# Will this change to a Trainium2 kernel pass its check?

The kernel runs 4 model parts in a row (aimv2, gmlpb, mamba370, rnnt) on the 8 cores of one Trainium2 chip. It is written with Tile and Bass and kept as a source tree under src/, which a build step joins into one file. The check builds it, runs it in the instruction-level simulator with the race detector on, and compares the outputs with a reference. The source before the change passes.

## The change

~~~diff
--- a/src/aimv2/attention.py
+++ b/src/aimv2/attention.py
@@ -105,7 +105,7 @@
         columns = vectors.turn(k, k.bank[1:3])
         lane, c = turned[2]
         lane.hold(nc.tensor, c)
-        warm(k, k.bank[3], 7)
+        warm(k, k.bank[3], 5)
         finished(k, "goff", *added[2:])
         finished(k, ["wsum", "wdiag", "prow"], (k.pe, counts[3]))
         finished(k, "wposT", *turned[2:])
--- a/src/aimv2/dense.py
+++ b/src/aimv2/dense.py
@@ -8,7 +8,7 @@
 from src.gmlpb.loads import constants
 from src.gmlpb.position import Turn, pad
 from src.mamba370 import weights
-ISSUE = {1: "down01", 2: "win1", 4: "win2", 5: "win0"}
+ISSUE = {1: "down01", 2: "win1", 4: "win2", 5: "down11"}
 def dense(k):
     nc = k.nc
     with section(k, "aimv2_dense"):
@@ -47,37 +47,33 @@
         k.act(nc.scalar.activation(k["hf"][:], k["spread"][:, vectors.A_LOG], ACT.Exp))
         copied[0].hold(nc.tensor, copied[1])
         k.dve.hold(nc.tensor, ready[-2])
-        pieces = [(k.bank[0], slice(0, 384)), (k.bank[4], slice(384, 512))]
+        pieces = [(k.bank[6], slice(0, 384)), (k.bank[4], slice(384, 512))]
         counts = [first_sums(k, 0, bank, cols=cols, late=(gate_up.GROUPS[-1][0], ready[-1])) for bank, cols in pieces]
-        sums = gate_up.later(k, 0, (k.bank[1], k.bank[2]))
-        ready = dense_in.norm_in(k, [(lambda i=i, p=p: first_out(k, 0, *p, counts[i]), p[1]) for i, p in enumerate(pieces)], k.bank[4])
-        k.stream.issue("down10")
-        nc.scalar.preload_act_table_set(GELU)
-        left = gate_up.later_out(k, 0, (k.bank[1], k.bank[2]), sums)
         k.io[0].hold(nc.tensor, rows)
         k.io[0].hold(nc.vector, rows)
-        done = dense_in.second_half(k, ready, [k.bank[b] for b in (0, 4, 1)], left)
+        seconds = [k.bank[b] for b in (5, 7, 0)]
+        dense_in.open_second(k, seconds)
+        ready = dense_in.norm_in(k, [(lambda i=i, p=p: first_out(k, 0, *p, counts[i]), p[1]) for i, p in enumerate(pieces)], k.bank[4])
+        nc.scalar.preload_act_table_set(GELU)
+        done = dense_in.second_half(k, ready, seconds)
         nc.scalar.preload_act_table_set(LN_EXP)
         c = dense_in.norm_second(k, done)
         ready = dense_in.rstd_second(k, c)
         send = dense_in.scale_second(k, ready)
         finished(k, "gvn", (k.dve, send))
         nc.scalar.preload_act_table_set(GELU)
-        banks = [k.bank[b] for b in (3, 6, 7)]
-        k.act.hold(nc.tensor, done[0])
+        banks = [k.bank[b] for b in (3, 1, 2)]
         counts = dense_in.first_half(k, banks)
-        k.pe.hold(nc.sync, counts[-1])
-        k.stream.issue("down11")
-        k.act.hold(nc.tensor, done[2])
-        turn.tiles(k.bank[0:2], 2)
-        sums = gate_up.later(k, 1, (k.bank[2], k.bank[4]))
-        dense_in.gelu_first(k, counts, banks)
-        gelued = k.act.n
+        k.act.hold(nc.tensor, done[1])
+        turn.tiles(seconds[0:2], 2)
+        sums = gate_up.later(k, 0, (k.bank[6], k.bank[4]))
+        gelued = list(dense_in.gelu_first(k, counts, banks))
         for _ in range(2):
             turned = turn.copy(nc.vector, k.dve)
-        end = gate_up.later_out(k, 1, (k.bank[2], k.bank[4]), sums)
+        end = gate_up.later_out(k, 0, (k.bank[6], k.bank[4]), sums)
         finished(k, "wposT", turned)
-        finished(k, ["bank0", "bank1"], turned)
-        finished(k, "bank2", (k.dve, end))
-        finished(k, "bank3", (k.act, gelued))
+        for b, c in zip((0, 3, 1, 2), [done[2], *gelued]):
+            finished(k, f"bank{b}", (k.act, c))
+        finished(k, ["bank4", "bank6"], (k.dve, end))
+        finished(k, ["bank5", "bank7"], turned)
 
--- a/src/aimv2/gate_up.py
+++ b/src/aimv2/gate_up.py
@@ -1,10 +1,10 @@
 from src.common.dims import ABC, ACT, ALU, D, OWN
 from src.common.lanes import Ring
 AHEAD = [(0, 3), (3, 3)]
-WHOLE = [(6, 2)]
-PART = [(8, 5), (13, 5), (18, 4)]
+WHOLE = [(6, 2), (8, 2), (10, 2)]
+PART = [(12, 5), (17, 5)]
 GROUPS = AHEAD + WHOLE + PART
-LATER = [(8, 4), (12, 5), (17, 5)]
+LATER = PART
 FIRST, LAST, ALL = (0, ABC), (ABC, D), (0, OWN)
 def _weight(k, which, f):
     if f < 20:
@@ -57,8 +57,8 @@
     sg_read = {}
     for g, (f0, cnt) in enumerate(GROUPS):
         pair = banks.take(nc.tensor)
-        tokens, width = (FIRST, OWN) if g < 2 else (ALL, OWN) if g < 3 else (FIRST, ABC)
-        read = _sums(k, pair, (f0, cnt), tokens, width, g < 3)
+        tokens, width = (FIRST, OWN) if g < 2 else (ALL, OWN) if g < 5 else (FIRST, ABC)
+        read = _sums(k, pair, (f0, cnt), tokens, width, g < 5)
         sg = k[f"sg{g % 2}"][:].rearrange("p i t -> p (i t)")[:, 0:width * cnt].rearrange("p (i t) -> p i t", t=width)
         view = [p[:, 0:width * cnt].rearrange("p (i t) -> p i t", t=width) for p in pair]
         k.pe.hold(nc.scalar, read[0])
--- a/src/aimv2/project.py
+++ b/src/aimv2/project.py
@@ -39,8 +39,9 @@
         view, c = flip(k, bank, k["h2_1"][:], 128, 4)
         k.pe.hold(nc.vector, c)
         gain = column(k, "aimv2_g_m", 8)
-        for t in range(8):
-            last = nc.vector.tensor_scalar(k["h2T"][:, t, ABC:ABC + D], view[:, t % 4, D * (t // 4):D * (t // 4) + D], gain[:, t:t + 1], None, ALU.mult)
+        for n in range(2):
+            tiles = slice(4 * n, 4 * n + 4)
+            last = nc.vector.tensor_tensor(k["h2T"][:, tiles, ABC:ABC + D], view[:, :, D * n:D * n + D], gain[:, tiles].unsqueeze(2).to_broadcast([128, 4, D]), ALU.mult)
         return k.dve, k.dve(last)
     def root(self):
         k, nc, dve, st = self.k, self.k.nc, self.k.dve, self.k["stats2"]
@@ -58,9 +59,11 @@
             k.dve.hold(nc.tensor, self.scaled[n])
             view, c = flip(k, banks[n], k["h2_0"][:, 512 * n:512 * n + 512], ABC, 4)
             k.pe.hold(engine, c)
-            for t in range(4):
-                to, g = k["h2T"][:, 4 * n + t, 0:ABC], gain[:, 4 * n + t:4 * n + t + 1]
-                last = engine.activation(to, view[:, t], ACT.Copy, scale=g) if engine is nc.scalar else engine.tensor_scalar(to, view[:, t], g, None, ALU.mult)
+            if engine is nc.vector:
+                last = engine.tensor_tensor(k["h2T"][:, 4:8, 0:ABC], view, gain[:, 4:8].unsqueeze(2).to_broadcast([128, 4, ABC]), ALU.mult)
+            else:
+                for t in range(4):
+                    last = engine.activation(k["h2T"][:, t, 0:ABC], view[:, t], ACT.Copy, scale=gain[:, t:t + 1])
             out.append((lane, lane(last)))
         return out
 
--- a/src/gmlpb/dense_in.py
+++ b/src/gmlpb/dense_in.py
@@ -19,20 +19,20 @@
     dve.hold(nc.tensor, c)
     view, c = flip(k, bank, xn[:], ABC, 4)
     return flip_out(k, k["ghT"][:], view, c, column(k, "gmlpb_g_a0", 8))
-def second_half(k, ready, banks, free):
+def open_second(k, banks):
+    for j in range(3):
+        k.nc.tensor.matmul(banks[j][0:ABC, :], k["ones"][32:33, 0:ABC], k["brow"][32:33, 512 * j:512 * j + 512], start=True, stop=False)
+def second_half(k, ready, banks):
     nc, pe, act = k.nc, k.pe, k.act
     done = []
     for j in range(3):
         ps = banks[j]
         (name, c0, n), = _weight(k, HALF + 512 * j, 512)
         k.stream.ready(nc.tensor, name)
-        if j == 2:
-            k.dve.hold(nc.tensor, free)
         for kt in range(4):
             k.dve.hold(nc.tensor, ready - 3 + kt)
-            nc.tensor.matmul(ps[0:ABC, :], k["ghT"][:, kt, :], k[name][:, kt, c0:c0 + n], start=kt == 0, stop=False)
-        c = pe(nc.tensor.matmul(ps[0:ABC, :], k["ones"][32:33, 0:ABC], k["brow"][32:33, 512 * j:512 * j + 512], start=False, stop=True))
-        pe.hold(nc.scalar, c)
+            last = nc.tensor.matmul(ps[0:ABC, :], k["ghT"][:, kt, :], k[name][:, kt, c0:c0 + n], start=False, stop=kt == 3)
+        pe.hold(nc.scalar, pe(last))
         done.append(act(nc.scalar.activation(k["gv"][:, 512 * j:512 * j + 512], ps[0:ABC, :], ACT.Gelu_apprx_tanh)))
     return done
 def norm_second(k, done):
@@ -65,5 +65,5 @@
         k.pe.hold(k.nc.scalar, counts[g])
         for i in range(cnt):
             last = k.nc.scalar.activation(k["uT"][:, u0 + i, :], banks[g][:, ABC * i:ABC * i + ABC], ACT.Gelu_apprx_tanh, bias=k["ucols"][:, u0 + i:u0 + i + 1])
-        k.act(last)
+        yield k.act(last)
 
--- a/src/gmlpb/dense_out.py
+++ b/src/gmlpb/dense_out.py
@@ -1,9 +1,10 @@
 from src.aimv2 import gate_up
-from src.aimv2.down import first_out, release, rest_out, rest_sums
+from src.aimv2.down import first_out
 from src.common.dims import ABC, ALU, LN_EXP
-from src.common.pe import Feed, warm
+from src.common.pe import warm
 from src.common.section import behind, finished, section
 from src.mamba370.own import norm_in, turned
+from src.rnnt import drive, loop
 def dense_out(k):
     nc, pe, dve = k.nc, k.pe, k.dve
     with section(k, "gmlpb_out"):
@@ -26,14 +27,14 @@
             for t in range(4 * g, 4 * g + 4):
                 mm = nc.tensor.matmul(k.bank[5][0:ABC, :], prod[:, t, :], k[f"wout{t // 6}"][:, t % 6, :], start=False, stop=t == 11)
         c = pe(mm)
-        multiplied = gate_up.later_mul(k, 2, k.bank[0:2])
+        multiplied = gate_up.later_mul(k, 1, (k.bank[0], k.bank[3]))
         finished(k, "hid", (dve, multiplied))
         for h in range(2):
             k.stream.release(f"wout{h}", pe, c)
         pe.hold(nc.vector, c)
         added = dve(nc.vector.tensor_tensor(y[:], k.bank[5][0:ABC, :], k["y0_0"][:, 0:512], ALU.add))
         finished(k, "y1", (dve, added))
-        k.first.take(8)
+        k.first.take(9)
         sent = norm_in(k, added, k.bank[6])
         finished(k, "send4", (dve, sent))
         dve.hold(nc.tensor, multiplied)
@@ -41,15 +42,12 @@
         finished(k, "y1T", (k.act, copied))
         k.first.drain()
         summed = pe.n
-        rest = Feed(rest_sums(k, k.bank[0], 0, 8))
-        rest.drain()
         first_out(k, 1, k.bank[7], count=summed)
-        summed = pe.n
-        release(k, 0)
+        state = loop.first(k, k.bank[3])
+        drive.bias_columns(k)
         last = warm(k, k.bank[4], 1, 64)
         k.pool(nc.gpsimd.memset(k["pre"][:, :, 0:4], 0.0))
-        rest_out(k, k.bank[0], summed, "x1_1")
-        finished(k, ["bank0", "bank1", "bank5", "bank6", "bank7"], (pe, summed), (dve, dve.n), (k.act, copied))
+        finished(k, ["bank0", "bank1", "bank3", "bank5", "bank6", "bank7"], (pe, summed), (dve, dve.n), (k.act, copied))
         finished(k, "bank4", (pe, last))
         behind(k)
 
--- a/src/gmlpb/spatial.py
+++ b/src/gmlpb/spatial.py
@@ -5,6 +5,7 @@
 from src.common.section import behind, finished, section
 from src.gmlpb.config import parts
 from src.mamba370.weights import tap_diagonals
+BANKS = (0, 3, 1, 2)
 def spatial(k):
     nc, pe = k.nc, k.pe
     with section(k, "gmlpb_spatial"):
@@ -12,7 +13,7 @@
         copied, started = [], False
         for q in range(2):
             for th in range(2):
-                ps = k.bank[2 * q + th]
+                ps = k.bank[BANKS[2 * q + th]]
                 for c in range(8):
                     for rows, cols in parts(q):
                         mm = nc.tensor.matmul(ps[rows, 0:384], recv[:, c, cols], wposT[:, c, 384 * th:384 * th + 384], start=c == 0, stop=c == 7)
@@ -25,15 +26,16 @@
                 copied.append((k.dve, k.dve(nc.vector.scalar_tensor_tensor(k[f"send3_{q}"][:, 4 * th:4 * th + 4, :], out, k["ucols"][:, 12 + q:13 + q], off, ALU.mult, ALU.add))))
         for q in range(2):
             finished(k, f"send3_{q}", copied[2 * q + 1])
-        for b in range(2, 4):
-            finished(k, f"bank{b}", copied[b])
+        for i in range(2, 4):
+            finished(k, f"bank{BANKS[i]}", copied[i])
         behind(k)
         k.dve.hold(nc.vector)
         tap_diagonals(k)
         k.dve.hold(nc.tensor, copied[1][1])
-        sums = gate_up.later(k, 2, k.bank[0:2])
-        gate_up.later_tanh(k, 2, k.bank[0], sums[0])
+        pair = (k.bank[0], k.bank[3])
+        sums = gate_up.later(k, 1, pair)
+        gate_up.later_tanh(k, 1, pair[0], sums[0])
         k.first = Feed(first_pieces(k, 1, k.bank[7]))
-        k.first.take(4)
+        k.first.take(3)
         finished(k, "bank7", (pe, sums[1]))
 
--- a/src/mamba370/partial.py
+++ b/src/mamba370/partial.py
@@ -14,13 +14,12 @@
         for f in range(2):
             last = g.tensor_scalar(k["mwos"][:, f], k["mwos"][:, f], column(k, "own_g_o", 2)[:, f:f + 1], None, ALU.mult)
         self.s.mark("wo", k.pool, last)
-    def product(self, t):
+    def product(self, t, f):
         k, s, nc = self.k, self.s, self.k.nc
         number, reader = BANKS[t]
         s.need(nc.tensor, "wo", reader)
-        for f in range(2):
-            s.need(nc.tensor, f"F{f}")
-            last = nc.tensor.matmul(k.bank[number][:], k["mwos"][:, f, 128 * t:128 * t + 128], k[f"send5_{f}"][:].rearrange("p c l -> p (c l)"), start=f == 0, stop=f == 1)
+        s.need(nc.tensor, f"F{f}")
+        last = nc.tensor.matmul(k.bank[number][:], k["mwos"][:, f, 128 * t:128 * t + 128], k[f"send5_{f}"][:].rearrange("p c l -> p (c l)"), start=f == 0, stop=f == 1)
         s.mark(f"Y{t}", k.pe, last)
     def out(self, t, engine, lane):
         k, s = self.k, self.s
--- a/src/mamba370/sequence.py
+++ b/src/mamba370/sequence.py
@@ -1,6 +1,5 @@
 from src.common.dims import LN_EXP
 from src.common.lanes import Steps
-from src.common.pe import warm
 from src.common.section import behind, finished, section
 from src.mamba370 import link, steps
 from src.mamba370.mix import Mix
@@ -87,12 +86,12 @@
         mix.finish(0)
         nc.scalar.preload_act_table_set(LN_EXP)
         mix.join(3)
-        s.need(nc.tensor, "behind")
-        warm(k, bank[0], 4)
+        for t in range(4):
+            part.product(t, 0)
         mix.product(3)
         mix.finish(1)
         for t in range(4):
-            part.product(t)
+            part.product(t, 1)
             part.out(t, *(act if t % 2 else dve))
         for b, name in ((1, "Uz1"), (4, "F1"), (5, "X2"), (6, "X3")):
             finished(k, f"bank{b}", s.at[name])
--- a/src/rnnt/drive.py
+++ b/src/rnnt/drive.py
@@ -4,8 +4,7 @@
 GATES = (("r", 0, 4), ("n", 2, 5), ("z", 1, 6))
 def sums(k, bank):
     return k.bank[bank][:, 0:4 * A].rearrange("p (t a) -> p t a", t=4)
-def biases(k, ready):
-    k.dve.hold(k.nc.tensor, ready)
+def biases(k):
     for _, gate, bank in GATES:
         mm(k, sums(k, bank), k["ident"][:], k["rbias"][:, 4 * gate:4 * gate + 4].unsqueeze(2).to_broadcast([128, 4, A]), True)
 def bias_columns(k):
--- a/src/rnnt/last.py
+++ b/src/rnnt/last.py
@@ -5,14 +5,12 @@
 from src.mamba370 import own
 from src.rnnt import drive, loop, mlp
 LOADS = {0: "rup0", 2: "rup1", 4: "rdn0", 6: "rdn1"}
+REST = (2, 1, 1, 1, 1, 1, 1, 2, 0, 1)
 def last(k):
     nc = k.nc
     with section(k, "last"):
-        nc.scalar.preload_act_table_set(LN_EXP)
-        drive.bias_columns(k)
-        state = loop.first(k, k.bank[5])
-        drive.biases(k, state)
-        first_n = loop.early(k, state)
+        drive.biases(k)
+        first_n = loop.early(k)
         padded = k.pool(nc.gpsimd.memset(k["trC"][:], 0.0))
         gained = own.gained(k)
         product = Feed(own.w_out(k, gained, k.bank[2]))
@@ -23,7 +21,7 @@
         ready = own.add(k, scale, k.bank[2], k.pe.n, "y2T0")
         driven = drive.drive(k, ready)
         k.pool.hold(nc.vector, padded)
-        at, rest = {}, Feed(rest_sums(k, k.bank[0], 8, 22))
+        at, rest = {}, Feed(rest_sums(k, k.bank[0], 0, 22))
         def between(i):
             if i in LOADS:
                 k.pe.hold(nc.sync)
@@ -32,11 +30,10 @@
                 at["rows"] = own.rows(k, at.get("second", ready), k.bank[2], f"y2T{i // 4}")
             if i in (1, 2):
                 at["sums"] = own.add_up(k, i - 1, k.bank[3])
-            if i:
-                rest.take(1)
-            if i == 7:
+            rest.take(REST[i])
+            if i == 9:
                 at["rest"] = k.pe.n
-                release(k, 1, 2)
+                release(k, 0, 1, 2)
             if i == 8:
                 mlp.early(k, k.dve.n)
             if i == 9:
@@ -46,7 +43,7 @@
                 own.rows_out(k, at["rows"], k.bank[2], i // 4)
             if i == 2:
                 at["second"] = own.add(k, scale, k.bank[3], at["sums"], "y2T1")
-            if i == 7:
+            if i == 9:
                 rest_out(k, k.bank[0], at["rest"], "y0_1")
         end = loop.loop(k, driven, first_n, between, after)
         nc.scalar.preload_act_table_set(LN_EXP)
--- a/src/rnnt/loop.py
+++ b/src/rnnt/loop.py
@@ -21,8 +21,7 @@
     k.pe.hold(nc.vector, c)
     dve(nc.vector.tensor_copy(k["h0T"][:], view))
     return dve(nc.vector.tensor_copy(k["state0"][:], view))
-def early(k, ready):
-    k.dve.hold(k.nc.tensor, ready)
+def early(k):
     k.stream.ready(k.nc.tensor, "rback0", "rback1")
     return {bank: _back(k, bank, gate, k["h0T"], 0) for bank, gate in BACK}[N]
 def loop(k, driven, first_n, between, after):
--- a/src/rnnt/plan.py
+++ b/src/rnnt/plan.py
@@ -3,9 +3,9 @@
 from src.common.dims import BF16, F32, SEQ
 from src.rnnt.config import DIM
 PLAN = {
-    "rbias": (W + 44160, [128, 12], BF16),
-    "h0T": (W + 44192, [128, 4, SEQ], BF16),
-    **{n: (W + 44256 + 96 * i, [128, 4, SEQ], F32) for i, n in enumerate(("state0", "state1", "rg", "zg", "ng", "rn", "rn2", "gap", "part"))},
+    "rbias": (W + 46464, [128, 12], BF16),
+    "h0T": (W + 46496, [128, 4, SEQ], BF16),
+    **{n: (W + 46560 + 96 * i, [128, 4, SEQ], F32) for i, n in enumerate(("state0", "state1", "rg", "zg", "ng", "rn", "rn2", "gap", "part"))},
     "trC": (W + 53536, [128, 4, 64], BF16),
     "bmd": (CONST + 1664, [128, DIM], BF16),
     "x3": (W + 54048, [128, 4, 64], F32),
--- a/src/schedule.py
+++ b/src/schedule.py
@@ -21,7 +21,7 @@
         10, 11,
         0, 13, 12,
         2, 7, 1, 14,
-        10, 3, 4, 8, 0]
+        10, 3, 13, 12, 0]
 def run(k):
     attention(k)
     turn = "R e S t -> S e R t"
~~~

## Review

The diff changes banks, weight groups and the calls that issue down10, down11 and win0. The first question is where streams are issued, made ready and released over src, and which names the ISSUE tables hold, since the diff drops the call for down10 and moves down11 to the table of src/aimv2/dense.py.

~~~text
$ grep -rnE 'down[01]|ISSUE|win0|stream\.(issue|ready|release)|def (issue|ready|release)' src
src/aimv2/down.py:10:        k.stream.ready(nc.tensor, f"down{n}{f // 8}")
src/aimv2/down.py:28:            k.stream.ready(nc.tensor, f"down{n}{f // 8}")
src/aimv2/down.py:34:def release(k, *pieces):
src/aimv2/down.py:37:            k.stream.release(f"down{n}{j}", k.pe, k.pe.n)
src/aimv2/project.py:12:            k.stream.ready(nc.tensor, f"wo{h // 4}")
src/aimv2/project.py:28:                k.stream.release(f"wo{j}", k.pe, c)
src/aimv2/dense.py:11:ISSUE = {1: "down01", 2: "win1", 4: "win2", 5: "win0"}
src/aimv2/dense.py:16:        k.stream.issue("wout0")
src/aimv2/dense.py:23:        k.stream.issue("wpg")
src/aimv2/dense.py:39:            if g in ISSUE:
src/aimv2/dense.py:40:                k.stream.issue(ISSUE[g])
src/aimv2/dense.py:54:        k.stream.issue("down10")
src/aimv2/dense.py:70:        k.stream.issue("down11")
src/aimv2/attention.py:43:        k.stream.issue("gate4")
src/aimv2/attention.py:96:        k.stream.issue("gu5")
src/aimv2/gate_up.py:20:            k.stream.ready(k.nc.tensor, name)
src/aimv2/gate_up.py:28:                k.stream.release(f"{m}{f // 4}", k.pe, k.pe.n)
src/aimv2/gate_up.py:30:                k.stream.release("gu5", k.pe, k.pe.n)
src/common/stream.py:25:    def issue(self, upto):
src/common/stream.py:34:    def ready(self, engine, *names):
src/common/stream.py:38:    def release(self, name, lane, count, last=True):
src/gmlpb/dense_in.py:28:        k.stream.ready(nc.tensor, name)
src/gmlpb/dense_in.py:53:            k.stream.ready(nc.tensor, *[name for name, *_ in pieces])
src/gmlpb/dense_in.py:61:        k.stream.release(f"win{j}", pe, pe.n)
src/gmlpb/dense_out.py:13:        k.stream.ready(nc.tensor, "wout0", "wout1")
src/gmlpb/dense_out.py:25:                k.stream.issue("down12")
src/gmlpb/dense_out.py:32:            k.stream.release(f"wout{h}", pe, c)
src/gmlpb/offset.py:6:    k.stream.ready(nc.scalar, name)
src/gmlpb/offset.py:18:        k.stream.release(f"wp{h}", k.pool, c)
src/gmlpb/position.py:8:        k.stream.ready(g, name)
src/gmlpb/position.py:14:            k.stream.release(name, k.pool, c)
src/gmlpb/spatial.py:22:                        k.stream.issue("wout1")
src/mamba370/partial.py:13:        k.stream.ready(g, "mwos")
src/mamba370/sequence.py:19:        k.stream.issue("rin1")
src/mamba370/sequence.py:71:        k.stream.release("wf", k.pe, k.pe.n)
src/mamba370/sequence.py:108:        k.stream.release("mwos", *s.at["Y3"])
src/mamba370/own.py:36:    k.stream.ready(k.nc.tensor, "mwo0", "mwo1")
src/mamba370/own.py:47:        k.stream.release(f"mwo{h}", k.pe, k.pe.n)
src/mamba370/weights.py:11:    k.stream.ready(nc.vector, name)
src/mamba370/weights.py:19:    k.stream.release(name, dve, dve(last), last=part > 0)
(48 lines in all)
~~~

The grep showed dense.py lines 11, 54 and 70 as the issue points that change, and gate_up.py lines 28 and 30 as releases. This read asks what dense.py does around `if g in ISSUE`, which banks and holds surround the moved calls, and which engine counts were held.

~~~text
$ cat -n src/aimv2/dense.py | sed -n '1,80p'
1	from src.aimv2 import gate_up
2	from src.aimv2.down import first_out, first_sums
3	from src.aimv2.project import Own
4	from src.common import vectors
5	from src.common.dims import ACT, GELU, LN_EXP, SILU
6	from src.common.section import finished, section
7	from src.gmlpb import dense_in
8	from src.gmlpb.loads import constants
9	from src.gmlpb.position import Turn, pad
10	from src.mamba370 import weights
11	ISSUE = {1: "down01", 2: "win1", 4: "win2", 5: "win0"}
12	def dense(k):
13	    nc = k.nc
14	    with section(k, "aimv2_dense"):
15	        own, turn = Own(k), Turn(k)
16	        k.stream.issue("wout0")
17	        rows = constants(k, k.io[0])
18	        own.last_sums()
19	        own.sums(0)
20	        own.last_root()
21	        c = own.sums(1)
22	        k.pe.hold(nc.sync, c)
23	        k.stream.issue("wpg")
24	        ready = [own.last_turn(k.bank[6])]
25	        own.root()
26	        turn.tiles(k.bank[4:6], 0)
27	        for lane, c in ready:
28	            lane.hold(nc.tensor, c)
29	        gate_up.ahead(k, 0, (k.bank[0], k.bank[1]))
30	        ready += own.turn((k.bank[7], k.bank[6]))
31	        gate_up.ahead(k, 1, (k.bank[2], k.bank[3]))
32	        k.stream.take(nc.vector)
33	        nc.scalar.preload_act_table_set(SILU)
34	        for _ in range(2):
35	            copied = turn.copy(nc.scalar, k.act)
36	        def behind(g):
37	            if g == 0:
38	                pad(k, nc.vector, k.dve, "wposT")
39	            if g in ISSUE:
40	                k.stream.issue(ISSUE[g])
41	            if g == 1:
42	                weights.halves(k)
43	            if 2 <= g <= 4:
44	                weights.fold(k, g - 2)
45	        ready = gate_up.gate_up(k, ready, behind)
46	        nc.scalar.preload_act_table_set(LN_EXP)
47	        k.act(nc.scalar.activation(k["hf"][:], k["spread"][:, vectors.A_LOG], ACT.Exp))
48	        copied[0].hold(nc.tensor, copied[1])
49	        k.dve.hold(nc.tensor, ready[-2])
50	        pieces = [(k.bank[0], slice(0, 384)), (k.bank[4], slice(384, 512))]
51	        counts = [first_sums(k, 0, bank, cols=cols, late=(gate_up.GROUPS[-1][0], ready[-1])) for bank, cols in pieces]
52	        sums = gate_up.later(k, 0, (k.bank[1], k.bank[2]))
53	        ready = dense_in.norm_in(k, [(lambda i=i, p=p: first_out(k, 0, *p, counts[i]), p[1]) for i, p in enumerate(pieces)], k.bank[4])
54	        k.stream.issue("down10")
55	        nc.scalar.preload_act_table_set(GELU)
56	        left = gate_up.later_out(k, 0, (k.bank[1], k.bank[2]), sums)
57	        k.io[0].hold(nc.tensor, rows)
58	        k.io[0].hold(nc.vector, rows)
59	        done = dense_in.second_half(k, ready, [k.bank[b] for b in (0, 4, 1)], left)
60	        nc.scalar.preload_act_table_set(LN_EXP)
61	        c = dense_in.norm_second(k, done)
62	        ready = dense_in.rstd_second(k, c)
63	        send = dense_in.scale_second(k, ready)
64	        finished(k, "gvn", (k.dve, send))
65	        nc.scalar.preload_act_table_set(GELU)
66	        banks = [k.bank[b] for b in (3, 6, 7)]
67	        k.act.hold(nc.tensor, done[0])
68	        counts = dense_in.first_half(k, banks)
69	        k.pe.hold(nc.sync, counts[-1])
70	        k.stream.issue("down11")
71	        k.act.hold(nc.tensor, done[2])
72	        turn.tiles(k.bank[0:2], 2)
73	        sums = gate_up.later(k, 1, (k.bank[2], k.bank[4]))
74	        dense_in.gelu_first(k, counts, banks)
75	        gelued = k.act.n
76	        for _ in range(2):
77	            turned = turn.copy(nc.vector, k.dve)
78	        end = gate_up.later_out(k, 1, (k.bank[2], k.bank[4]), sums)
79	        finished(k, "wposT", turned)
80	        finished(k, ["bank0", "bank1"], turned)
~~~

The diff rewrites GROUPS and LATER, and gate_up calls banks.take for each group. This read of gate_up.py asks how groups, weights, releases, sg tiles, the hidden tile and the later functions are ordered.

~~~text
$ cat -n src/aimv2/gate_up.py | sed -n '1,80p'
1	from src.common.dims import ABC, ACT, ALU, D, OWN
2	from src.common.lanes import Ring
3	AHEAD = [(0, 3), (3, 3)]
4	WHOLE = [(6, 2)]
5	PART = [(8, 5), (13, 5), (18, 4)]
6	GROUPS = AHEAD + WHOLE + PART
7	LATER = [(8, 4), (12, 5), (17, 5)]
8	FIRST, LAST, ALL = (0, ABC), (ABC, D), (0, OWN)
9	def _weight(k, which, f):
10	    if f < 20:
11	        name = f"{('gate', 'up')[which]}{f // 4}"
12	        return name, k[name][:, :, 128 * (f % 4):128 * (f % 4) + 128]
13	    return "gu5", k["gu5"][:, which, :, 128 * (f - 20):128 * (f - 20) + 128]
14	def _sums(k, pair, tiles, tokens, width, free=True):
15	    (f0, cnt), (t0, n) = tiles, tokens
16	    for f in range(f0, f0 + cnt):
17	        counts = []
18	        for which in range(2):
19	            name, w = _weight(k, which, f)
20	            k.stream.ready(k.nc.tensor, name)
21	            at = width * (f - f0) + (t0 if width == OWN else 0)
22	            for kt in range(8):
23	                last = k.nc.tensor.matmul(pair[which][:, at:at + n], w[:, kt, :], k["h2T"][:, kt, t0:t0 + n], start=kt == 0, stop=kt == 7)
24	            if f == f0 + cnt - 1 or f % 4 == 3:
25	                counts.append(k.pe(last))
26	        if free and (f % 4 == 3 or f == 21):
27	            for m in ("gate", "up") if f < 20 else ():
28	                k.stream.release(f"{m}{f // 4}", k.pe, k.pe.n)
29	            if f == 21:
30	                k.stream.release("gu5", k.pe, k.pe.n)
31	    return counts
32	def ahead(k, g, pair):
33	    _sums(k, pair, AHEAD[g], LAST, OWN, False)
34	def later(k, g, pair):
35	    return _sums(k, pair, LATER[g], LAST, D)
36	def _tokens(g, bank):
37	    return bank[:, 0:D * LATER[g][1]].rearrange("p (i t) -> p i t", t=D)
38	def later_tanh(k, g, bank, count):
39	    k.pe.hold(k.nc.scalar, count)
40	    k.dve.hold(k.nc.scalar)
41	    return k.act(k.nc.scalar.activation(k["dth"][:, 0:LATER[g][1]], _tokens(g, bank), ACT.Tanh, scale=0.5))
42	def later_mul(k, g, pair, count=0):
43	    nc, (f0, cnt) = k.nc, LATER[g]
44	    part = k["dpart"][:, 0:cnt]
45	    k.dve(nc.vector.scalar_tensor_tensor(part, k["dth"][:, 0:cnt], 1.0, _tokens(g, pair[0]), ALU.add, ALU.mult))
46	    k.pe.hold(nc.vector, count)
47	    k.dve.hold(nc.vector)
48	    return k.dve(nc.vector.scalar_tensor_tensor(k["hid"][:, f0:f0 + cnt, ABC:OWN], part, 0.5, _tokens(g, pair[1]), ALU.mult, ALU.mult))
49	def later_out(k, g, pair, counts):
50	    k.act.hold(k.nc.vector, later_tanh(k, g, pair[0], counts[0]))
51	    return later_mul(k, g, pair, counts[1])
52	def gate_up(k, ready, behind):
53	    nc, act, dve, hid = k.nc, k.act, k.dve, k["hid"]
54	    banks = Ring([(k.bank[2 * i], k.bank[2 * i + 1]) for i in range(2)])
55	    for lane, c in ready:
56	        lane.hold(nc.tensor, c)
57	    sg_read = {}
58	    for g, (f0, cnt) in enumerate(GROUPS):
59	        pair = banks.take(nc.tensor)
60	        tokens, width = (FIRST, OWN) if g < 2 else (ALL, OWN) if g < 3 else (FIRST, ABC)
61	        read = _sums(k, pair, (f0, cnt), tokens, width, g < 3)
62	        sg = k[f"sg{g % 2}"][:].rearrange("p i t -> p (i t)")[:, 0:width * cnt].rearrange("p (i t) -> p i t", t=width)
63	        view = [p[:, 0:width * cnt].rearrange("p (i t) -> p i t", t=width) for p in pair]
64	        k.pe.hold(nc.scalar, read[0])
65	        if g >= 2:
66	            dve.hold(nc.scalar, sg_read[g - 2])
67	        c = act(nc.scalar.activation(sg, view[0], ACT.Silu))
68	        act.hold(nc.vector, c)
69	        k.pe.hold(nc.vector, read[1])
70	        sg_read[g] = dve(nc.vector.tensor_tensor(hid[:, f0:f0 + cnt, 0:width], sg, view[1], ALU.mult))
71	        banks.give((act, c), (dve, sg_read[g]))
72	        behind(g)
73	    return [sg_read[g] for g in range(len(GROUPS))]
~~~

The code around the diff calls banks.take, k.act.hold and pe.hold, and gate_up imports Ring from src/common/lanes.py. This read asks what hold, call and take do.

~~~text
$ cat -n src/common/lanes.py | sed -n '1,80p'
1	class Lane:
2	    def __init__(self, tc, name):
3	        self.sem, self.n, self.seen = tc.alloc_semaphore(name), 0, {}
4	    def restart(self):
5	        self.n, self.seen = 0, {}
6	    def __call__(self, inst, by=1):
7	        inst.then_inc(self.sem, by)
8	        self.n += by
9	        return self.n
10	    def dma(self, inst):
11	        return self(inst, 16)
12	    def hold(self, engine, count=None):
13	        count = self.n if count is None else count
14	        if count > self.seen.get(engine.engine, 0):
15	            engine.wait_ge(self.sem, count)
16	            self.seen[engine.engine] = count
17	class Ring:
18	    def __init__(self, items):
19	        self.items, self.turn = list(items), -1
20	        self.credit = [None] * len(self.items)
21	    def take(self, *engines):
22	        self.turn += 1
23	        credit = self.credit[self.turn % len(self.items)]
24	        for lane, count in credit or ():
25	            for engine in engines:
26	                lane.hold(engine, count)
27	        return self.items[self.turn % len(self.items)]
28	    def give(self, *credit):
29	        self.credit[self.turn % len(self.items)] = credit
30	class Steps:
31	    def __init__(self, k):
32	        self.k, self.at, self.reader = k, {}, {}
33	    def need(self, engine, *names):
34	        for name in names:
35	            lane, count = self.at[name]
36	            lane.hold(engine, count)
37	    def mark(self, name, lane, inst):
38	        self.at[name] = (lane, lane(inst))
39	    def take(self, engine, buffer, reader):
40	        if buffer in self.reader:
41	            self.need(engine, self.reader[buffer])
42	        self.reader[buffer] = reader
~~~

The grep pointed to down.py lines 10 and 28, where the down pieces are made ready, and line 37, where they are released. This read asks which hidden columns first_pieces and rest_sums read and what guards the banks they write.

~~~text
$ cat -n src/aimv2/down.py | sed -n '1,60p'
1	from src.common.dims import ABC, ALU, D
2	from src.common.pe import Feed
3	from src.common.section import finished
4	TILES = 22
5	def first_pieces(k, n, bank, lo=0, hi=TILES, cols=slice(0, 512), late=(TILES, 0)):
6	    nc = k.nc
7	    for f in range(lo, hi):
8	        if f == late[0]:
9	            k.dve.hold(nc.tensor, late[1])
10	        k.stream.ready(nc.tensor, f"down{n}{f // 8}")
11	        last = nc.tensor.matmul(bank[0:ABC, cols], k["hid"][:, f, 0:ABC], k[f"down{n}{f // 8}"][:, f % 8, cols], start=f == lo, stop=f == hi - 1)
12	        if f == hi - 1:
13	            k.pe(last)
14	        yield
15	def first_sums(k, *args, **kwargs):
16	    Feed(first_pieces(k, *args, **kwargs)).drain()
17	    return k.pe.n
18	def first_out(k, n, bank, cols=slice(0, 512), count=None):
19	    k.pe.hold(k.nc.vector, count)
20	    place = slice(512 * n + cols.start, 512 * n + cols.stop)
21	    c = k.dve(k.nc.vector.tensor_tensor(k["y0_0"][:, place], bank[0:ABC, cols], k["x1_0"][:, place], ALU.add))
22	    finished(k, "y0_0", (k.dve, c))
23	    return c
24	def rest_sums(k, bank, lo, hi):
25	    nc = k.nc
26	    for f in range(lo, hi):
27	        for n in range(2):
28	            k.stream.ready(nc.tensor, f"down{n}{f // 8}")
29	            last = nc.tensor.matmul(bank[D * n:D * n + D, :], k["hid"][:, f, ABC:ABC + D], k[f"down{n}{f // 8}"][:, f % 8, :], start=f == lo, stop=f == hi - 1)
30	        if f == hi - 1:
31	            k.pe(last)
32	        if f % 2:
33	            yield
34	def release(k, *pieces):
35	    for j in pieces:
36	        for n in range(2):
37	            k.stream.release(f"down{n}{j}", k.pe, k.pe.n)
38	def rest_out(k, bank, count, name):
39	    k.pe.hold(k.nc.vector, count)
40	    finished(k, name, (k.dve, k.dve(k.nc.vector.tensor_tensor(k[name][:], bank[:], k["x1_1"][:], ALU.add))))
~~~

GROUPS in gate_up.py and the Ring put the last two groups before the change on banks 0, 1 and then 2, 3, and dense.py lines 49 to 51 hold sg_read of the last two groups. down.py line 37 shows release of both halves, and the diff moves release of piece 0 to the last section. This read of src/common/stream.py asks how issue, ready and release order weights and slots.

~~~text
$ cat -n src/common/stream.py | sed -n '1,75p'
1	from src.common.arena import RING, SLOT, SLOTS
2	from src.common.lanes import Lane
3	from src.common.section import finished
4	class Stream:
5	    def __init__(self, k, loads, slots):
6	        self.k, self.loads, self.next = k, loads, 0
7	        self.lane = [Lane(k.tc, f"slot{s}") for s in range(SLOTS + 1)]
8	        self.slot = {load[0]: s for load, s in zip(loads, slots, strict=True)}
9	        self.holder, self.freed = {}, set()
10	        self.credit, self.arrival = {}, {}
11	        k.lanes += self.lane
12	        k.loose |= set(self.lane)
13	    def restart(self):
14	        self.credit, self.arrival = {}, {}
15	    def take(self, engine):
16	        name, shape, _ = self.loads[self.next]
17	        s = self.slot[name]
18	        old = self.holder.get(s)
19	        assert old is None or old in self.freed, f"{name} would overwrite {old}, which is still in use"
20	        for lane, count in self.credit.pop(s, ()):
21	            lane.hold(engine, count)
22	        self.holder[s] = name
23	        self.next += 1
24	        return self.k.place(name, RING + SLOT * s, shape)
25	    def issue(self, upto):
26	        k = self.k
27	        while upto not in self.holder.values() or self.holder[self.slot[upto]] != upto:
28	            name, _, parts = self.loads[self.next]
29	            t, lane = self.take(k.nc.sync), self.lane[self.slot[name]]
30	            for where, src in parts(k):
31	                lane.dma(k.nc.sync.dma_start(out=t[where], in_=src))
32	            self.arrival[name] = lane.n
33	            finished(k, name, (lane, lane.n))
34	    def ready(self, engine, *names):
35	        for name in names:
36	            if name in self.arrival:
37	                self.lane[self.slot[name]].hold(engine, self.arrival[name])
38	    def release(self, name, lane, count, last=True):
39	        s = self.slot[name]
40	        arrived = [(self.lane[s], self.arrival[name])] if name in self.arrival else []
41	        finished(self.k, name, *arrived, (lane, count))
42	        if last:
43	            self.credit[s] = ((lane, count),)
44	            self.freed.add(name)
~~~

The earlier lines did not show placement or order of the weights. This search asks for addresses relative to W and the order list of the stream, and where the tiles moved in src/rnnt/plan.py lie.

~~~text
$ grep -rnE '\bW \+|^W =|^[A-Z_]+ = .*W|Slot|slots|"(wp|win|rback|rin|rup|mwo)[a-z0-9]*"|f"(down|win|gate|up|rup|rin)' src
src/aimv2/down.py:10:        k.stream.ready(nc.tensor, f"down{n}{f // 8}")
src/aimv2/down.py:11:        last = nc.tensor.matmul(bank[0:ABC, cols], k["hid"][:, f, 0:ABC], k[f"down{n}{f // 8}"][:, f % 8, cols], start=f == lo, stop=f == hi - 1)
src/aimv2/down.py:28:            k.stream.ready(nc.tensor, f"down{n}{f // 8}")
src/aimv2/down.py:29:            last = nc.tensor.matmul(bank[D * n:D * n + D, :], k["hid"][:, f, ABC:ABC + D], k[f"down{n}{f // 8}"][:, f % 8, :], start=f == lo, stop=f == hi - 1)
src/aimv2/down.py:37:            k.stream.release(f"down{n}{j}", k.pe, k.pe.n)
src/aimv2/plan.py:8:    "wqkv": (W + 20480, [128, 3, 8, 128], BF16),
src/aimv2/plan.py:9:    "qT": (W + 26624, [128, T], BF16),
src/aimv2/plan.py:10:    "kT": (W + 29184, [128, T], BF16),
src/aimv2/plan.py:11:    "v": (W + 31744, [128, 10, 132], BF16),
src/aimv2/plan.py:12:    "garows": (W + 34400, [128, 8], BF16),
src/aimv2/plan.py:13:    "ga": (W + 34400 + 256, [128, 8], F32),
src/aimv2/plan.py:14:    "stats1": (W + 34688, [128, 2, 16], F32),
src/aimv2/plan.py:15:    "junk": (W + 34816, [128, DIM], BF16),
src/aimv2/plan.py:16:    "squares": (W + 31744, [128, DIM], BF16),
src/aimv2/plan.py:17:    **{f"xn{i}": (W + 36864 + 2048 * i, [128, DIM], BF16) for i in range(XN)},
src/aimv2/plan.py:18:    **{f"xt{i}": (W + 45056 + 2048 * i, [128, DIM], BF16) for i in range(TILES)},
src/aimv2/plan.py:19:    **{f"pT{i}": (W + 38912 + 1024 * i, [128, 512], BF16) for i in range(PT)},
src/aimv2/plan.py:20:    "diag": (W + 47104, [128, 4, 128], BF16),
src/aimv2/plan.py:21:    "nmb0": (W + 48128, [128, 512], BF16),
src/aimv2/plan.py:22:    "nmb1": (W + 49152, [128, 512], BF16),
src/aimv2/plan.py:23:    "mixn": (W + 50176, [128, 4, 128], BF16),
src/aimv2/plan.py:28:    "rinv": (CONST + 5440, [128, 12], F32),
src/aimv2/plan.py:32:    "x1_1": (W + 4096, [128, 512], F32),
src/aimv2/plan.py:33:    "h2_0": (W + 6144, [ABC, DIM], BF16),
src/aimv2/plan.py:34:    "h2_1": (W + 8192, [128, 512], BF16),
src/aimv2/plan.py:35:    "h2T": (W + 9216, [128, 8, OWN], BF16),
src/aimv2/plan.py:36:    "y0_0": (W + 12352, [ABC, DIM], BF16),
src/aimv2/plan.py:37:    "y0_1": (W + 14400, [128, 512], BF16),
src/aimv2/plan.py:38:    "stats2": (W + 15424, [128, 16], F32),
src/aimv2/plan.py:39:    "hid": (W + 32768, [128, 22, OWN], BF16),
src/aimv2/plan.py:40:    "sg0": (W + 39808, [128, 3, OWN], BF16),
src/aimv2/plan.py:41:    "sg1": (W + 40768, [128, 3, OWN], BF16),
src/aimv2/plan.py:42:    "dth": (W + 15488, [128, 5, D], BF16),
src/aimv2/plan.py:43:    "dpart": (W + 39808, [128, 5, D], F32),
src/aimv2/plan.py:44:    "xo_0": (W + 59136, [ABC, DIM], BF16),
src/aimv2/plan.py:45:    "xo_1": (W + 61184, [128, 512], BF16),
src/aimv2/dense.py:11:ISSUE = {1: "down01", 2: "win1", 4: "win2", 5: "win0"}
src/aimv2/dense.py:23:        k.stream.issue("wpg")
src/aimv2/attention.py:15:FRONT = ("SQ0", "SQ1", "RT0", "SC0", "RT1", "T0", "SC1", "T1", "D0", "SQ2", "Wk", "D1", "RT2", "SC2", "k0a", "SQ3", "T2", "Wq", "RT3", "Ek0a",
src/aimv2/loads.py:14:DOWN = [[(f"down{n}{j}", [128, 8, 512], _down(n, j, cnt)) for j, cnt in enumerate((8, 8, 6))] for n in range(2)]
(132 lines in all)
~~~

stream.py lines 15 to 24 show a slot is taken only after its former weight is freed, with the wait on the engine given to take (sync in issue, line 29); plan lines show hid at W + 32768 and sg0 at W + 39808. The placement of the moved rnnt tiles is not yet settled. Which tiles of src start near W + 46464 to W + 47424?

~~~text
$ grep -rnE 'W \+ (3[6-9]|4[0-9]|5[0-4])[0-9]{3}|^PLAN|\* i\b.*\[|^(XN|TILES|PT|ABC|D|OWN|W|RING|SLOT|SLOTS|SEQ|CONST)\b.*=' src
src/aimv2/down.py:4:TILES = 22
src/aimv2/norm.py:41:        out, ps = k["hT"][:, :, 128 * i:128 * i + 128], k.bank[i % 2][:].bitcast(BF16).rearrange("p (k n) -> p k n", k=8)
src/aimv2/config.py:3:TILES = 10
src/aimv2/plan.py:5:XN, PT = 4, 8
src/aimv2/plan.py:6:PLAN = {
src/aimv2/plan.py:17:    **{f"xn{i}": (W + 36864 + 2048 * i, [128, DIM], BF16) for i in range(XN)},
src/aimv2/plan.py:18:    **{f"xt{i}": (W + 45056 + 2048 * i, [128, DIM], BF16) for i in range(TILES)},
src/aimv2/plan.py:19:    **{f"pT{i}": (W + 38912 + 1024 * i, [128, 512], BF16) for i in range(PT)},
src/aimv2/plan.py:20:    "diag": (W + 47104, [128, 4, 128], BF16),
src/aimv2/plan.py:21:    "nmb0": (W + 48128, [128, 512], BF16),
src/aimv2/plan.py:22:    "nmb1": (W + 49152, [128, 512], BF16),
src/aimv2/plan.py:23:    "mixn": (W + 50176, [128, 4, 128], BF16),
src/aimv2/plan.py:40:    "sg0": (W + 39808, [128, 3, OWN], BF16),
src/aimv2/plan.py:41:    "sg1": (W + 40768, [128, 3, OWN], BF16),
src/aimv2/plan.py:43:    "dpart": (W + 39808, [128, 5, D], F32),
src/aimv2/qkv.py:36:            last = nc.tensor.matmul(bank[:, at:at + 128], k["hT"][:, kt, 128 * i:128 * i + 128], k["wqkv"][:, 2, kt, :], start=kt == 0, stop=kt == 7)
src/aimv2/gate_up.py:54:    banks = Ring([(k.bank[2 * i], k.bank[2 * i + 1]) for i in range(2)])
src/schedule.py:16:SLOT = [*range(14), 1,
src/common/arena.py:5:CONST = 0
src/common/arena.py:8:RING = 86 * KB
src/common/arena.py:9:SLOT = 8 * KB
src/common/arena.py:10:SLOTS = 14
src/common/consts.py:3:PLAN = {
src/common/vectors.py:9:PLAN = {
src/common/vectors.py:48:        lane.dma(start(out=k["urows"][13:14, 64 * i:64 * i + 64], in_=g[128:192].unsqueeze(0)))
src/common/vectors.py:54:        lane.dma(start(out=k["brows"][32 + 32 * i:33 + 32 * i, SKIP], in_=ins["mamba370_skip"].rearrange("(f i) -> i f", i=2)[i:i + 1], allow_slow_non_contiguous=True))
src/gmlpb/config.py:2:TILES = 12
src/gmlpb/config.py:7:    return [(slice(64 * i, 64 * i + 64), slice(128, 192)) for i in range(2)] if q else [(slice(0, 128), slice(0, 128))]
src/gmlpb/dense_in.py:57:                    last = nc.tensor.matmul(banks[g][lo:lo + n, ABC * i:ABC * i + ABC], k[name][:, kt, c0:c0 + n], k["ghT"][:, kt, :], start=kt == 0, stop=kt == 3)
src/gmlpb/dense_in.py:67:            last = k.nc.scalar.activation(k["uT"][:, u0 + i, :], banks[g][:, ABC * i:ABC * i + ABC], ACT.Gelu_apprx_tanh, bias=k["ucols"][:, u0 + i:u0 + i + 1])
src/gmlpb/plan.py:6:PLAN = {
src/gmlpb/plan.py:10:    "goff": (W + 41728, [128, 2, T], F32),
src/gmlpb/plan.py:12:    "wdiag": (W + 51200, [ABC + 1, CORES, ABC], BF16),
src/gmlpb/plan.py:13:    "brow": (W + 47872, [128, HALF], BF16),
src/gmlpb/plan.py:14:    "gxn": (W + 50976, [ABC, DIM], BF16),
src/gmlpb/plan.py:15:    "ghT": (W + 52000, [128, 4, ABC], BF16),
src/gmlpb/plan.py:16:    "gstats": (W + 52768, [ABC, 32], F32),
src/gmlpb/plan.py:17:    "gv": (W + 52896, [ABC, HALF], BF16),
src/gmlpb/plan.py:18:    "send3_0": (W + 52896, [128, CORES, ABC], BF16),
src/gmlpb/plan.py:19:    "send3_1": (W + 54432, [128, CORES, ABC], BF16),
(59 lines in all)
~~~

The diff changes numbers in src/schedule.py, which stream.py line 8 turns into slots. What is the slot list, which load has each slot, and in which order do the sections run?

~~~text
$ cat -n src/schedule.py | sed -n '1,60p'
1	from src.aimv2 import loads as aimv2_loads
2	from src.aimv2.attention import attention
3	from src.aimv2.dense import dense
4	from src.common import exchange, outputs
5	from src.common.dims import ABC
6	from src.gmlpb import loads as gmlpb_loads
7	from src.gmlpb.dense_out import dense_out
8	from src.gmlpb.spatial import spatial
9	from src.mamba370 import loads as mamba_loads
10	from src.mamba370.sequence import sequence
11	from src.rnnt.last import last
12	from src.rnnt import loads as rnnt_loads
13	LOADS = [*gmlpb_loads.POSITION, *aimv2_loads.FIRST, mamba_loads.W_IN[0], gmlpb_loads.W_OUT[0], *mamba_loads.W_IN[1:], *aimv2_loads.DOWN[0],
14	         *gmlpb_loads.W_IN, *aimv2_loads.DOWN[1][:2], gmlpb_loads.W_OUT[1], aimv2_loads.DOWN[1][2], mamba_loads.W_OUT[2], *mamba_loads.W_OUT[:2], *rnnt_loads.GATES[2:],
15	         *rnnt_loads.GATES[:2], *rnnt_loads.DENSE]
16	SLOT = [*range(14), 1,
17	        0, 14, 2, 3,
18	        4, 5, 6,
19	        7, 0, 2,
20	        8, 9,
21	        10, 11,
22	        0, 13, 12,
23	        2, 7, 1, 14,
24	        10, 3, 4, 8, 0]
25	def run(k):
26	    attention(k)
27	    turn = "R e S t -> S e R t"
28	    exchange.send(k, (k["recv1a"][:], k["send1a"][:], turn), (k["recv1b"][:], k["send1b"][:], turn))
29	    dense(k)
30	    exchange.send(k, (k["recv2"][0:ABC], k["gvn"][:].rearrange("p (s f) -> p s f", s=8), "R t S f -> S t R f"))
31	    spatial(k)
32	    exchange.send(k, *[(k[f"recv3_{q}"][:], k[f"send3_{q}"][:], "R f S t -> S f R t") for q in range(2)])
33	    dense_out(k)
34	    exchange.send(k, (k["recv4"][:], k["send4"][:], "R p q l -> S p R q l"))
35	    arrived = k.nc.gpsimd.tensor_copy(k["ghalf"][0:1, 0:1], k["recv4"][0:1, 0, 0, 0:1])
36	    early = outputs.gather_early(k, arrived)
37	    sequence(k)
38	    exchange.send(k, *[(k[f"recv5_{f}"][:], k[f"send5_{f}"][:], "R p S l -> S p R l") for f in range(2)])
39	    arrived = k.nc.gpsimd.tensor_copy(k["ghalf"][0:1, 1:2], k["recv5_1"][0:1, 0, 0:1])
40	    with k.tc.issue_after(arrived.ins):
41	        exchange.send(k, *[(k[f"recvb_{i}"][:], k[f"sendb_{i}"][:], "R p S q l -> S p R q l") for i in range(2)])
42	    outputs.store_early(k, *early)
43	    last(k)
44	    outputs.late(k, arrived)
~~~

schedule.py lines 16 to 24 give the slots and lines 25 to 44 the section order, and the grep put goff from W + 41728 to brow at W + 47872 in src/gmlpb/plan.py. The list was cut before the mamba370 plan. Is any tile there placed over W + 46464 to W + 47424, where rbias, h0T and the states move while mamba370 runs?

~~~text
$ cat -n src/mamba370/plan.py | sed -n '1,80p'
1	from src.common.arena import CONST, EXTRA, RECV
2	from src.common.arena import WORK as W
3	from src.common.dims import AB, BF16, CORES, F32
4	from src.mamba370.config import DIM, T
5	PLAN = {
6	    "dtap": (W + 41856, [128, 16, 128], BF16),
7	    "dskip": (W + 45952, [128, 2, 128], BF16),
8	    "hn": (W + 16896, [AB, 512], BF16),
9	    "mjunk": (W + 17920, [AB, 512], BF16),
10	    "send4": (W + 18944, [128, 4, AB], BF16),
11	    "mstats": (W + 64896, [128, 8], F32),
12	    "recv4": (RECV + 8704, [128, CORES, 4, AB], BF16),
13	    "mhT": (W + 20448, [128, 4, T], BF16),
14	    "pre": (W + 24544, [128, 4, 516], BF16),
15	    "u": (W + 28672, [128, 4, T], BF16),
16	    "zs": (W + 9728, [128, 2, T], BF16),
17	    **{n: (CONST + 2688 + 64 * i, [128, 4, 4], F32) for i, n in enumerate(("xb", "ab", "da", "runp"))},
18	    "parts": (CONST + 3744, [128, 4, 12], BF16),
19	    "runt": (CONST + 3840, [128, 4, 4], F32),
20	    "run3": (W + 47872, [12, T], BF16),
21	    "runc": (W + 51968, [128, 4, 4], F32),
22	    "dtc": (W + 52032, [128, 4, 4], F32),
23	    "vd": (W + 52096, [128, 4, 4, 64], BF16),
24	    "gt": (W + 54144, [128, 1280], BF16),
25	    "fd0": (W + 56704, [128, 1280], BF16),
26	    "fd1": (W + 16896, [128, 1280], BF16),
27	    "lt0": (W + 59264, [128, 1280], BF16),
28	    "lt1": (W + 61824, [128, 1280], BF16),
29	    "dg0": (W + 6144, [128, 4, 128], F32),
30	    "dg1": (W + 49920, [128, 4, 128], F32),
31	    "th0": (W, [128, T], BF16),
32	    "th1": (W + 1024, [128, T], BF16),
33	    "th2": (W + 2048, [128, T], BF16),
34	    "th3": (W + 3072, [128, T], BF16),
35	    "send5_0": (EXTRA + 6144, [128, CORES, AB], BF16),
36	    "send5_1": (EXTRA + 7168, [128, CORES, AB], BF16),
37	    "recv5_0": (RECV + 12800, [128, CORES, AB], BF16),
38	    "recv5_1": (RECV + 13824, [128, CORES, AB], BF16),
39	    "sendb_0": (W, [128, CORES, 2, AB], BF16),
40	    "sendb_1": (W + 2048, [128, CORES, 2, AB], BF16),
41	    "recvb_0": (RECV, [128, CORES, 2, AB], BF16),
42	    "recvb_1": (RECV + 2048, [128, CORES, 2, AB], BF16),
43	    "gfull": (W + 20480, [128, 2, CORES, AB], BF16),
44	    "mg": (W + 24576, [128, 2, CORES, AB], BF16),
45	    "sq": (W + 26624, [128, 2, CORES, AB], BF16),
46	    "y2": (W + 22528, [AB, DIM], BF16),
47	    "y1T": (W + 19712, [128, 4, AB], BF16),
48	    "mrs": (W + 6144, [128, AB], F32),
49	    "mpart": (W + 6400, [128, 4, AB], F32),
50	    "y2T0": (W + 7424, [128, 4, AB], BF16),
51	    "y2T1": (W + 8192, [128, 4, AB], BF16),
52	}
~~~

The new dense_out.py writes h0T, state0 and rbias in gmlpb_out, and drive.py and loop.py each drop a dve hold. What does src/common/section.py wait for between sections, and what do finished and behind do?

~~~text
$ cat -n src/common/section.py | sed -n '1,80p'
1	from contextlib import contextmanager
2	@contextmanager
3	def section(k, name):
4	    for lane in k.lanes:
5	        lane.restart()
6	    k.stream.restart()
7	    k.used, k.early, done = {}, {}, {}
8	    with k.tc.tile_critical(name=name, done=done):
9	        yield
10	        ends = [(lane, lane.n) for lane in k.lanes if lane.n and lane not in k.loose]
11	        for tensor_name, tensor in k.used.items():
12	            for lane, count in k.early.get(tensor_name, ends):
13	                done.setdefault((lane.sem, count), []).append(tensor[:])
14	        for lane in k.lanes:
15	            if lane.n:
16	                done.setdefault((lane.sem, lane.n), [])
17	    k.used = None
18	def finished(k, names, *at):
19	    last = {}
20	    for lane, count in at:
21	        last[lane] = max(count, last.get(lane, 0))
22	    at = tuple(last.items())
23	    for n in [names] if isinstance(names, str) else names:
24	        k.early[n] = at
25	def behind(k):
26	    t = k["scrap"]
27	    k.dve(k.nc.vector.memset(t[0:1, 0:1], 0.0))
28	    k.act(k.nc.scalar.copy(t[32:33, 0:1], k["eps"][32:33, :]))
29	    if k.pool.n:
30	        k.pool.hold(k.nc.gpsimd)
31	        k.pool(k.nc.gpsimd.memset(t[64:65, 0:1], 0.0))
~~~

dskip ends at W + 45952 + 512 = W + 46464, and 46560 + 9 * 96 = 47424 stays below run3 at 47872. section.py lines 10 to 13 cover used, unmarked tiles with the ends of the lanes outside k.loose. Open: early product halves, release of mwo0 and mwo1 before rup1 and rdn0, bias_columns, bank 0 in last. Which lines set their banks and order?

~~~text
$ grep -rnE 'BANKS =|BANKS\[|"mwo|part\.(product|out)|mix\.[a-z]+\(|mlp\.|product\.(take|drain)|def (w_out|add_up|bias_columns|between|after)|rbias|take\(nc.tensor|take\(self|"behind"|rest\b.*=|k\.bank\[[01]\], k\[?|rdn1|y0_1' src
src/aimv2/norm.py:33:        s.take(nc.tensor, i % 2, f"D{i}")
src/aimv2/plan.py:37:    "y0_1": (W + 14400, [128, 512], BF16),
src/aimv2/dense.py:29:        gate_up.ahead(k, 0, (k.bank[0], k.bank[1]))
src/aimv2/dense.py:52:        sums = gate_up.later(k, 0, (k.bank[1], k.bank[2]))
src/aimv2/dense.py:56:        left = gate_up.later_out(k, 0, (k.bank[1], k.bank[2]), sums)
src/aimv2/scores.py:7:    def take(self, name, reader):
src/aimv2/scores.py:10:        self.s.take(self.k.nc.tensor, b, reader)
src/aimv2/attend.py:17:            s.take(nc.tensor, bank, f"X{b}_{g}")
src/aimv2/attend.py:40:                s.take(nc.tensor, bank, f"NA{b}")
src/aimv2/qkv.py:21:        s.take(nc.tensor, BANK[name], "E" + name)
src/aimv2/qkv.py:34:            s.take(nc.tensor, VBANK[g], f"EV{g}")
src/aimv2/gate_up.py:59:        pair = banks.take(nc.tensor)
src/common/outputs.py:35:        y2, rest, y3 = gather(k, ("y2_all", 512, 1024, _tokens(k["y2"], AB)), ("y0_rest", 512, 1024, _last(k["y0_1"])), ("y3_all", 480, 512, _halves(k["y3"])))
src/common/stream.py:15:    def take(self, engine):
src/common/lanes.py:21:    def take(self, *engines):
src/common/lanes.py:39:    def take(self, engine, buffer, reader):
src/common/pe.py:23:    def take(self, n=1):
src/gmlpb/dense_out.py:44:        rest = Feed(rest_sums(k, k.bank[0], 0, 8))
src/mamba370/mix.py:30:        s.need(k.nc.vector, f"X{h}", "diagonal", "behind", *([f"R{h - 2}"] if h > 1 else []))
src/mamba370/link.py:21:    s.mark("behind", k.act, last)
src/mamba370/partial.py:3:BANKS = ((3, "F0"), (0, "behind"), (2, "Uz0"), (7, "vd"))
src/mamba370/partial.py:13:        k.stream.ready(g, "mwos")
src/mamba370/partial.py:15:            last = g.tensor_scalar(k["mwos"][:, f], k["mwos"][:, f], column(k, "own_g_o", 2)[:, f:f + 1], None, ALU.mult)
src/mamba370/partial.py:19:        number, reader = BANKS[t]
src/mamba370/partial.py:23:            last = nc.tensor.matmul(k.bank[number][:], k["mwos"][:, f, 128 * t:128 * t + 128], k[f"send5_{f}"][:].rearrange("p c l -> p (c l)"), start=f == 0, stop=f == 1)
src/mamba370/partial.py:29:        s.mark(f"O{t}", lane, copy(k[f"sendb_{t // 2}"][:, :, t % 2, :], k.bank[BANKS[t][0]][:].rearrange("p (c l) -> p c l", c=8)))
src/mamba370/sequence.py:41:        mix.spread(0)
src/mamba370/sequence.py:43:        mix.spread(1)
src/mamba370/sequence.py:45:        mix.cut(0)
src/mamba370/sequence.py:48:        mix.near(0)
src/mamba370/sequence.py:49:        mix.cut(1)
src/mamba370/sequence.py:52:        mix.near(1)
src/mamba370/sequence.py:58:        mix.far(0)
src/mamba370/sequence.py:62:        mix.spread(2)
src/mamba370/sequence.py:63:        mix.skip(0, "U1")
src/mamba370/sequence.py:64:        link.turn_values(k, s, bank[7], "behind")
src/mamba370/sequence.py:65:        mix.far(1)
src/mamba370/sequence.py:66:        mix.cut(2)
src/mamba370/sequence.py:67:        mix.join(0)
src/mamba370/sequence.py:68:        mix.spread(3)
(82 lines in all)
~~~

The last lines gave product banks 3, 0, 2, 7 with readers F0, behind, Uz0 and vd, and y0_1 gathered in outputs.py line 35. They were cut before src/rnnt, so mwo release, bias_columns and the other users of bank 0 in last stay open. Does the changed kernel pass the check?

## Verdict

1. The change regroups gate and up tiles, moves banks, issues down11 sooner, splits the mamba product, and moves rnnt preparation and tiles. 2. Seven groups in the Ring end with banks 2, 3 and then 0, 1. The hold on ready[-2] (dense.py 49) covers the first; down.py 8-9 waits for ready[-1] at f = 17, the start of the last group, before open_second writes bank 0. Thus first_half may write banks 3, 1, 2. 3. Banks 6 and 7 had readers in own.turn, held in gate_up.py 55-56; banks 4 and 5 are covered by copied (dense.py 48). The use of 6 and 4 by gate_up.later follows the dve holds in second_half. 4. Slots: f = 11 now lies in group 4, whose release frees gate2 and up2 before the issue at group 5 (gate_up.py 26-28); stream.py 19-21 asserts and waits. 5. dskip ends at W + 45952 + 512 = W + 46464, where rbias begins; the states end at 47424, below run3 at 47872. 6. rbias and h0T cross a section end; section.py 10-13 supplies the ends of the lanes outside k.loose for used, unmarked tiles. 7. The product banks 3, 0, 2, 7 keep their reader waits (partial.py 3); the banks of mix.product(3) were not read. 8. Open, weighed as small: mwo0 and mwo1 freed before rup1 and rdn0 take their likely slots, bias_columns, other users of bank 0 in last. Likely all hold.

Forecast: passes.

## The check

~~~text
tile_stack_aimv2_gmlpb_mamba370_rnnt.py: 52 modules, 2239 lines
Relative error of output 0 in the simulator: 3.594e-03
Relative error of output 1 in the simulator: 5.473e-03
Relative error of output 2 in the simulator: 7.301e-03
Relative error of output 3 in the simulator: 8.547e-03
1 passed
~~~

## What the pass rests on

The run answered the question: 1 passed, so the open points did no harm here. In the changed kernel open_second writes bank 0 only after first_sums has waited for ready[-1]. Does the run fail when open_second, with its loads' holds, goes ahead of first_sums?

The last group of gate_up (17, 5) takes banks 0 and 1 from the Ring. The Scalar engine reads bank 0 for Silu, and ready[-1] counts the Vector multiply that follows it. The PE waits for ready[-1] in down.py lines 8-9, inside first_sums, and open_second then writes bank 0. Moved ahead of first_sums, open_second has behind it the hold on ready[-2], which belongs to the group on banks 2 and 3, so the PE bias matmul into bank 0 is not ordered after the Silu read. The race detector should report a data race on bank 0.

~~~diff
--- a/src/aimv2/dense.py
+++ b/src/aimv2/dense.py
@@ -48,11 +48,11 @@
         copied[0].hold(nc.tensor, copied[1])
         k.dve.hold(nc.tensor, ready[-2])
         pieces = [(k.bank[6], slice(0, 384)), (k.bank[4], slice(384, 512))]
-        counts = [first_sums(k, 0, bank, cols=cols, late=(gate_up.GROUPS[-1][0], ready[-1])) for bank, cols in pieces]
         k.io[0].hold(nc.tensor, rows)
         k.io[0].hold(nc.vector, rows)
         seconds = [k.bank[b] for b in (5, 7, 0)]
         dense_in.open_second(k, seconds)
+        counts = [first_sums(k, 0, bank, cols=cols, late=(gate_up.GROUPS[-1][0], ready[-1])) for bank, cols in pieces]
         ready = dense_in.norm_in(k, [(lambda i=i, p=p: first_out(k, 0, *p, counts[i]), p[1]) for i, p in enumerate(pieces)], k.bank[4])
         nc.scalar.preload_act_table_set(GELU)
         done = dense_in.second_half(k, ready, seconds)
~~~

PSUM bank conflict: the race detector should stop the run with PsumBankConflict on PSUM bank 0, between the bias matmul of open_second on the PE and the Silu read of the last gate_up group on the Scalar engine.

~~~text
tile_stack_aimv2_gmlpb_mamba370_rnnt.py: 52 modules, 2239 lines
E   concourse.bass_interp.WorkerRaceCondition: Worker process crashed during simulation: 1 (exit code 1), 2 (exit code 1), 3 (exit code 1), 4 (exit code 1), 5 (exit code 1), 6 (exit code 1), 7 (exit code 1), 8 (exit code 1)
E   Worker 1 raised bass_rust.PsumBankConflict: PSUM bank conflict (core 0): PE WRITE(bank0) and the earlier Activation READ(bank0) both use PSUM bank 0, partitions 0-31, and nothing orders them: the earlier instruction is Activation instruction #103 and engine PE is only synchronized with Activation instructions through #102. Two engines may not access one 2048-byte PSUM bank within the same 32-partition quadrant at the same time, reads included and whether or not their bytes overlap (here partitions 0-127 on Activation and 0-95 on PE): the bank is one single-ported RAM per partition and the hardware does not arbitrate. On trn2 the NEFF runs to completion and NRT reports TRAINIUM_NC_ERROR_TYPE_PSUM_COLLISION (NRT_EXEC_COMPLETED_WITH_ERR, code 1004), a colliding read can return corrupted data and a colliding Activation or DVE write is mostly dropped; measured for every pairing of a PE write, an Activation read or write and a DVE read or write in one block, clean across quadrants and across banks. Order the two with a semaphore wait, or put them on different banks. (neuron-cc's schedu
E   Prior Instruction I-2007 : ACT Activation wait:S[dve]>=97 out=[dt.bfloat16@timed_kernel/sg0_1600_set:[[480, 128], [1, 480]]] in=[dt.float32@bank0_set:[[512, 128], [1, 480]], 0, 1, 0] func=ActivationFunctionType.Silu  update:S[act]++1 layer=timed_kernel
E   Current Instruction I-2019 :  PE Matmult out=[dt.float32@bank0_set:[[512, 96], [1, 512]]] in=[dt.bfloat16@timed_kernel/brow_1333_set+50176:[[1536, 1], [1, 512]], dt.bfloat16@timed_kernel/ones_101_set+4096:[[128, 1], [1, 96]]] start_tensor_calc=True stop_tensor_calc=False tile_size=(32, 128) tile_position=(32, 0)  layer=timed_kernel
E   Prior READ AP: PhysicalAccessPattern(ap=[[512, 128], [1, 480]], offset=0, dtype=dt.float32, dynamic_ap_info=None, memref='bank0', memsetref='bank0_set', shape_register=None, bass_ap=None)
E   Current WRITE AP: PhysicalAccessPattern(ap=[[512, 96], [1, 512]], offset=0, dtype=dt.float32, dynamic_ap_info=None, memref='bank0', memsetref='bank0_set', shape_register=None, bass_ap=None)
E   Prior Instruction Traceback:
E     File "test_sim_stack_aimv2_gmlpb_mamba370_rnnt.py", line 1161, in test_tile_stack_aimv2_gmlpb_mamba370_rnnt
E       _rtest()
E     File "test_sim_stack_aimv2_gmlpb_mamba370_rnnt.py", line 867, in test_tile_stack_aimv2_gmlpb_mamba370_rnnt
E       _ret = tile_stack_aimv2_gmlpb_mamba370_rnnt_kernel(tc, ins, outs)
E     File "src/main.py:26, in tile_stack_aimv2_gmlpb_mamba370_rnnt_kernel
E       schedule__run(k)
E     File "src/schedule.py:29, in schedule__run
E       aimv2_dense__dense(k)
E     File "src/aimv2/dense.py:45, in aimv2_dense__dense
E       ready = aimv2_gate_up__gate_up(k, ready, behind)
E     File "src/aimv2/gate_up.py:67, in aimv2_gate_up__gate_up
E       c = act(nc.scalar.activation(sg, view[0], common_dims__ACT.Silu))
E   Current Instruction Traceback:
E     File "test_sim_stack_aimv2_gmlpb_mamba370_rnnt.py", line 1161, in test_tile_stack_aimv2_gmlpb_mamba370_rnnt
E       _rtest()
E     File "test_sim_stack_aimv2_gmlpb_mamba370_rnnt.py", line 867, in test_tile_stack_aimv2_gmlpb_mamba370_rnnt
E       _ret = tile_stack_aimv2_gmlpb_mamba370_rnnt_kernel(tc, ins, outs)
E     File "src/main.py:26, in tile_stack_aimv2_gmlpb_mamba370_rnnt_kernel
E       schedule__run(k)
E     File "src/schedule.py:29, in schedule__run
E       aimv2_dense__dense(k)
E     File "src/aimv2/dense.py:54, in aimv2_dense__dense
E       gmlpb_dense_in__open_second(k, seconds)
E     File "src/gmlpb/dense_in.py:24, in gmlpb_dense_in__open_second
E       k.nc.tensor.matmul(banks[j][0:common_dims__ABC, :], k["ones"][32:33, 0:common_dims__ABC], k["brow"][32:33, 512 * j:512 * j + 512], start=True, stop=False)
E   (The other workers' errors are in this exception's `raised`, and on stderr.)
1 failed
~~~

## Why

In the changed src/aimv2/gate_up.py the last group, (17, 5), takes banks 0 and 1; its Silu reads bank 0, and ready[-1] counts the Vector multiply that follows. In src/aimv2/down.py lines 8-9 the PE waits for ready[-1] inside first_sums, and open_second then writes bank 0. The changed kernel passed. With open_second ahead of first_sums, worker 1 raised PsumBankConflict between that Silu read, Activation instruction #103, and the PE matmul, which was synchronized only through #102. This bears out the bank 0 order; the runs do not isolate the change's other parts.

To carry away: in both passing versions the PE's first write to bank 0 after gate_up followed its wait for the multiply of the last group on that bank, and the run with the write ahead of that wait failed.

Read before the verdict: src/aimv2/dense.py:1-80, src/aimv2/gate_up.py:1-80, src/common/lanes.py:1-80, src/aimv2/down.py:1-60, src/common/stream.py:1-75, src/schedule.py:1-60, src/mamba370/plan.py:1-80, src/common/section.py:1-80.
